# Will this change to a Trainium2 kernel pass its check?

The kernel runs 3 model parts in a row (retnet, t5enc, opt) on the 8 cores of one Trainium2 chip. It is written with Tile and Bass and kept as a source tree under src/, which a build step joins into one file. The check builds it, runs it in the instruction-level simulator with the race detector on, and compares the outputs with a reference. The source before the change passes.

## The change

~~~diff
--- a/src/common/handover.py
+++ b/src/common/handover.py
@@ -5,6 +5,7 @@
         self.arrival = None
     def give(self, block, b, c0=0, c1=OWN):
         self.arrival = block.gather((self.landing(b)[:, :, c0:c1], self.own(b)[:, c0:c1]), read=block.take())
+        return self.arrival
 class Output:
     def __init__(self, nc, ids, out):
         self.nc, self.ids, self.out = nc, ids, out
--- a/src/retnet/ffn.py
+++ b/src/retnet/ffn.py
@@ -24,17 +24,17 @@
     turn_rows(L, L.hr[b][:, 0], L.hid[b], "hidden")
 def share_hid(L, b):
     own, sibling = (rows(L.hr[b][:, slot]) for slot in range(2))
-    L.ffn_block.pair(sibling, own, L.ffn_block.take(), L.ffn_block.take())
+    L.arrival = L.ffn_block.pair(sibling, own, L.ffn_block.take(), L.ffn_block.take())
 def down_proj(L, b):
     pair = lambda k, i: (L.hr[b][:, k // NE, k % NE, :], L.wdn[k][:, :, i * P : (i + 1) * P])
     total = PartialSum(L, "d", NE, pair, "out")
     total.run()
     y = L.tile("yp", [P, PAIRS, 2, P])
     total.leave(y, L.x1[b])
-    L.ffn_block.scatter(L.parts[b], y, slice(0, 2), L.ffn_block.take(), L.ffn_block.take())
+    L.arrival = L.ffn_block.scatter(L.parts[b], y, slice(0, 2), L.ffn_block.take(), L.ffn_block.take())
 def finish(L, b):
     add_parts(L.nc, L.next.own(b), L.x1[b][:], L.parts[b])
-    L.next.give(L.rows_block, b)
+    L.arrival = L.next.give(L.rows_block, b)
 def store(L, b):
     L.output.store(b, L.next.landing(b))
 
--- a/src/retnet/outproj.py
+++ b/src/retnet/outproj.py
@@ -23,5 +23,5 @@
     if b in EARLY:
         L.mix_block.gather((L.x1r[b][:], L.x1s[b][:]))
     else:
-        L.ffn_block.gather((L.x1r[b][:], L.x1s[b][:]), read=L.ffn_block.take())
+        L.arrival = L.ffn_block.gather((L.x1r[b][:], L.x1s[b][:]), read=L.ffn_block.take())
 
--- a/src/retnet/steps.py
+++ b/src/retnet/steps.py
@@ -14,8 +14,7 @@
 qk5 gate4 M4 rope5 O0 v5 V5 X0 O1 s5 fade5 g5 G5 X1
 pv5 ln5 o2 gate5 r2 T5 close
 """
-FFN = "open_ffn m5 O3 X2 U0 X3 O4 H0 U1 X4 O5 X5 close"
-LAST = "open_rows U2 H1 D0 U3 H2 D1 F0 U4 H3 D2 F1 U5 H4 D3 F2"
+FFN = "open_ffn m5 O3 X2 U0 X3 O4 H0 U1 X4 O5 H1 X5 hold close"
 class RetNet(Layer):
     def __init__(self, program):
         super().__init__(program, "retnet", 0, PLACES, SETS)
@@ -56,6 +55,7 @@
     "T": attention.turn_mix, "m": attention.share_mix, "M": chain(attention.turn_mix, attention.share_mix),
     "o": outproj.project_mix, "r": outproj.residual, "O": chain(outproj.project_mix, outproj.residual),
     "X": outproj.send_x1, "U": chain(ffn.second_rms, ffn.up_proj, ffn.gelu),
+    "hold": lambda L: L.stream.hold(L.arrival),
     "H": chain(ffn.turn_hid, ffn.share_hid), "D": ffn.down_proj, "F": ffn.finish, "S": ffn.store,
 }
 
--- a/src/schedule.py
+++ b/src/schedule.py
@@ -7,9 +7,14 @@
 from src.t5enc import plan as t5enc_plan
 from src.t5enc import steps as t5enc
 RETNET_TO_T5ENC = (
-    ("t5enc", "load_bias load_up gains x0"), ("retnet", "H5 D4 F3"), ("t5enc", "x1"), ("retnet", "D5 F4"),
-    ("t5enc", "x2 kp0,0 r0 ke0,0"), ("retnet", "F5 close S0 S1 S2 S3"), ("t5enc", "q0,0 x3 k1,0 q1,0 x4 x5"),
-    ("retnet", "S4 S5"), ("t5enc", "load_gate load_out kp0,1 r1 ke0,1"),
+    ("t5enc", "tiles load_gains wk0"), ("retnet", "open_rows U2 D0 hold"), ("t5enc", "wk1"), ("retnet", "H2 hold"), ("t5enc", "wq0"),
+    ("retnet", "U3 D1 hold"), ("t5enc", "wq1"), ("retnet", "H3 F0 U4 D2 hold"), ("t5enc", "wv0"),
+    ("retnet", "H4 hold"), ("t5enc", "wv1"), ("retnet", "F1 U5"), ("t5enc", "gains x0"),
+    ("retnet", "H5 hold"), ("t5enc", "bias0"), ("retnet", "D3 hold"), ("t5enc", "bias1"),
+    ("retnet", "F2 D4 hold"), ("t5enc", "bias2"), ("retnet", "F3"), ("t5enc", "x1"),
+    ("retnet", "D5 hold"), ("t5enc", "bias3"), ("retnet", "F4"), ("t5enc", "x2 kp0,0 r0 ke0,0"),
+    ("retnet", "F5 hold close"), ("t5enc", "q0,0 x3 k1,0 q1,0 load_up load_out"),
+    ("retnet", "S0 S1 S2 S3"), ("t5enc", "x4 x5"), ("retnet", "S4 S5"), ("t5enc", "load_gate kp0,1 r1 ke0,1"),
 )
 keep_apart(
     retnet_plan.PLACES, "hr parts yp wdn wdn3 x1 x1_early",
@@ -26,8 +31,7 @@
     "rows xn_full w0 h m mix hid stats res1 bias mask eps bn mv rstd first_gb first_gb32 vrow vcol own_gb own_gb32")
 banks_apart(t5enc_plan.SETS, "down", opt_plan.SETS, "acc t")
 ORDER = (
-    ("retnet", "begin"), ("retnet", retnet.ATTENTION), ("t5enc", "load_kqv"), ("retnet", retnet.FFN),
-    ("t5enc", "tiles load_gains"), ("retnet", retnet.LAST),
+    ("retnet", "begin"), ("retnet", retnet.ATTENTION), ("retnet", retnet.FFN),
     *RETNET_TO_T5ENC,
     ("t5enc", t5enc.ATTENTION), ("t5enc", t5enc.FFN),
     *T5ENC_TO_OPT,
--- a/src/t5enc/loads.py
+++ b/src/t5enc/loads.py
@@ -2,10 +2,12 @@
 from src.common.hw import CORES, KT, OWN, P
 from src.common.stream import Load
 from src.t5enc.config import FT, T, ZW
-def _projection(L, name):
-    tile = L.tile(name.replace("_", ""), [P, KT, OWN])
-    setattr(L, name.replace("_", ""), tile)
-    return Load(name, tile, tile[:], L.ins[name][:, :].rearrange("(a p) n -> p a n", p=P))
+def load_projection(L, kind, part):
+    n = KT // 2
+    tile = L.tile(f"w{kind}", [P, n, OWN], slot=part)
+    getattr(L, f"w{kind}").tiles[part * n] = tile
+    src = L.ins[f"w_{kind}"][part * n * P : (part + 1) * n * P, :].rearrange("(a p) n -> p a n", p=P)
+    L.stream.load(Load(f"w_{kind}{part}", tile, tile[:], src))
 def _bias_window(L, h):
     pb = L.ins["pos_bias"]
     window = bass.AP(tensor=pb.tensor if hasattr(pb, "tensor") else pb, offset=h * (2 * T - 1), ap=[[1, P], [1, ZW]])
@@ -16,11 +18,9 @@
     L.stream.load(
         Load("g_a", L.gv, L.gv[:], L.ins["g_a"][:].rearrange("(a n) -> a n", n=P)),
         Load("g_m", L.gv2, L.gv2[:], L.ins["g_m"][:].rearrange("(a n) -> a n", a=1)))
-def load_kqv(L):
-    L.stream.load(_projection(L, "w_k"), _projection(L, "w_q"), _projection(L, "w_v"))
-def load_bias(L):
-    L.Z = L.tiles("Z", [P, ZW])
-    L.stream.load(*(_bias_window(L, h) for h in range(4)))
+def load_bias(L, h):
+    L.Z[h] = L.tile("Z", [P, ZW], slot=h)
+    L.stream.load(_bias_window(L, h))
 def load_output_weights(L):
     L.wo = L.tile("wo", [P, KT, OWN])
     L.stream.load(Load("w_o", L.wo, L.wo[:], L.ins["w_o"][:, :].rearrange("(i p) n -> p i n", p=P)))
--- a/src/t5enc/plan.py
+++ b/src/t5enc/plan.py
@@ -20,7 +20,7 @@
         ("hidall0", ALL_HALF, FT), ("gs", 4 * HALF, 2), ("us", 4 * HALF, 2), ("ge", 4 * HALF, 2), ("hid", 2 * HALF, 4)),
     lay(R4 + 45056, ("Rh", 4 * T), ("hidall1_last", ALL_HALF)),
     lay(R5, ("wg", 2 * KT * FT * P)),
-    lay(PROJ, ("wk", 2 * KT * OWN), ("wq", 2 * KT * OWN), ("wv", 2 * KT * OWN)),
+    lay(PROJ, ("wk", KT * OWN, 2), ("wq", KT * OWN, 2), ("wv", KT * OWN, 2)),
     lay(PROJ, ("x1all1", 2 * ALL_HALF)),
     lay(R6, ("x1all0", 2 * ALL_HALF)),
     lay(R7, ("junk", ROWS)),
--- a/src/t5enc/qkv.py
+++ b/src/t5enc/qkv.py
@@ -5,7 +5,7 @@
     weights = {"k": L.wk, "q": L.wq}[which]
     cols = slice(h * HALF, (h + 1) * HALF)
     mine = slice(pair * P, (pair + 1) * P)
-    return Sum(L, which, [P, HALF], KT, lambda kt: (weights[:, kt, mine], L.xT[:, kt, cols]), "acc")
+    return Sum(L, which, [P, HALF], KT, lambda kt: (weights[kt][:, mine], L.xT[:, kt, cols]), "acc")
 def _evacuate(L, which, ps, pair, h):
     {"k": _evacuate_k, "q": _evacuate_q}[which](L, ps, pair, h)
 def project_kq(L, which, pair, h):
@@ -23,6 +23,6 @@
         out=L.qT[:, pair, h * TH : (h + 1) * TH, ::-1], in0=ps[:].rearrange("p (a b) -> p a b", b=P), scalar=0.125,
         in1=L.R[:, h * HALF : (h + 1) * HALF].rearrange("p (a b) -> p a b", b=P), op0=ALU.mult, op1=ALU.mult)
 def project_v(L, tt):
-    total = Sum(L, "v", [P, OWN], KT, lambda kt: (L.xT[:, kt, tt * P : (tt + 1) * P], L.wv[:, kt, :]), "acc")
+    total = Sum(L, "v", [P, OWN], KT, lambda kt: (L.xT[:, kt, tt * P : (tt + 1) * P], L.wv[kt]), "acc")
     return total.chunks(4, 0.52, lambda ps: times_rows(L.nc, L.v[:, tt, :], ps[:], L.rstd[:, tt : tt + 1]))
 
--- a/src/t5enc/steps.py
+++ b/src/t5enc/steps.py
@@ -2,6 +2,7 @@
 from src.common.hw import CORES, F32, OWN, P
 from src.common.program import Layer
 from src.common.steps import Fillers
+from src.common.stream import Pieces
 from src.t5enc import attention, ffn, loads, outproj, qkv, start
 from src.t5enc.config import FT, HALF, PAIRS, T, TT
 from src.t5enc.down import down, late_rows
@@ -26,7 +27,8 @@
         super().__init__(program, "t5enc", 1, PLACES, SETS)
         self.fill = Fillers()
         self.u = attention.units(self)
-        self.early, self.PT, self.y1, self.sq, self.gu = {}, {}, {}, {}, {}
+        self.wk, self.wq, self.wv = (Pieces() for _ in range(3))
+        self.early, self.Z, self.PT, self.y1, self.sq, self.gu = {}, {}, {}, {}, {}, {}
     def inlet(self):
         self.x = self.tile("x", [P, CORES, TT, OWN])
         self.xs = self.tile("xs", [P, TT, OWN])
@@ -55,8 +57,8 @@
 STEPS = {
     "open_first": open_first, "open_second": open_second, "open_hidden": open_hidden, "open_rows": open_rows,
     "close": lambda L: L.exchange.close(),
-    "tiles": start.start_tiles, "load_gains": loads.load_gains, "load_kqv": loads.load_kqv,
-    "load_bias": loads.load_bias, "load_out": loads.load_output_weights, "load_up": loads.load_up,
+    "tiles": start.start_tiles, "load_gains": loads.load_gains, "bias": loads.load_bias,
+    **{f"w{kind}": lambda L, part, kind=kind: loads.load_projection(L, kind, part) for kind in "kqv"}, "load_out": loads.load_output_weights, "load_up": loads.load_up,
     "load_gate": loads.load_gate, "load_down": loads.load_down,
     "gains": start.turn_gains, "x": start.take, "r": start.statistics,
     "k": lambda L, pair, h: now(L, qkv.project_kq(L, "k", pair, h)),
~~~

## Review

The diff reorders RETNET_TO_T5ENC, cuts retnet.LAST and splits the t5enc loads, so the order and the keep_apart lists in src/schedule.py come first. Which tiles do the lists keep apart between retnet and t5enc?

~~~text
$ cat -n src/schedule.py | sed -n '1,60p'
1	from src.common.arena import banks_apart, keep_apart
2	from src.common.steps import run
3	from src.opt import plan as opt_plan
4	from src.opt import steps as opt
5	from src.retnet import plan as retnet_plan
6	from src.retnet import steps as retnet
7	from src.t5enc import plan as t5enc_plan
8	from src.t5enc import steps as t5enc
9	RETNET_TO_T5ENC = (
10	    ("t5enc", "load_bias load_up gains x0"), ("retnet", "H5 D4 F3"), ("t5enc", "x1"), ("retnet", "D5 F4"),
11	    ("t5enc", "x2 kp0,0 r0 ke0,0"), ("retnet", "F5 close S0 S1 S2 S3"), ("t5enc", "q0,0 x3 k1,0 q1,0 x4 x5"),
12	    ("retnet", "S4 S5"), ("t5enc", "load_gate load_out kp0,1 r1 ke0,1"),
13	)
14	keep_apart(
15	    retnet_plan.PLACES, "hr parts yp wdn wdn3 x1 x1_early",
16	    t5enc_plan.PLACES, "x xs xT wk wq wv Z kT qT v junk ones flip gv gv2 gT gT2 ms rstd hi lo")
17	banks_apart(retnet_plan.SETS, "out", t5enc_plan.SETS, "turned acc")
18	T5ENC_TO_OPT = (
19	    ("opt", "tiles vectors"), ("t5enc", t5enc.LAST), ("opt", "w_q w_k table columns0 columns1"),
20	    ("t5enc", "D0 D1 D2 hold_rows"), ("opt", "w_v w_o consts n0"), ("t5enc", "close"), ("opt", "open"),
21	    ("t5enc", "D3"), ("opt", "t0 n1"), ("t5enc", "D4"), ("opt", "t1 n2"), ("t5enc", "D5,0,2 D5,1,2"),
22	    ("opt", "t2 late_consts"),
23	)
24	keep_apart(
25	    t5enc_plan.PLACES, "hidall1 hidall1_last wd x1res yown late_rows more_rows last_rows", opt_plan.PLACES,
26	    "rows xn_full w0 h m mix hid stats res1 bias mask eps bn mv rstd first_gb first_gb32 vrow vcol own_gb own_gb32")
27	banks_apart(t5enc_plan.SETS, "down", opt_plan.SETS, "acc t")
28	ORDER = (
29	    ("retnet", "begin"), ("retnet", retnet.ATTENTION), ("t5enc", "load_kqv"), ("retnet", retnet.FFN),
30	    ("t5enc", "tiles load_gains"), ("retnet", retnet.LAST),
31	    *RETNET_TO_T5ENC,
32	    ("t5enc", t5enc.ATTENTION), ("t5enc", t5enc.FFN),
33	    *T5ENC_TO_OPT,
34	    ("opt", "plan finish close"),
35	)
36	def trace(layers):
37	    steps = {"retnet": retnet.STEPS, "t5enc": t5enc.STEPS, "opt": opt.STEPS}
38	    for name, order in ORDER:
39	        run(layers[name], order, steps[name])
~~~

Lines 14-16 of src/schedule.py keep wk, wq, wv, Z and other tiles apart from hr, parts, yp, wdn, wdn3, x1 and x1_early; the weights of load_up and load_out stand outside that list by these names. src/t5enc/plan.py is in the diff. At which offsets do wk, wq, wv, Z and the up and output weights lie, and who shares those bytes?

~~~text
$ cat -n src/t5enc/plan.py | sed -n '1,60p'
1	from src.common.arena import lay, plan
2	from src.common.floor import CONSTANTS, R1, R2, R3, R4, R5, R6, R7
3	from src.common.hw import CORES, D, KT, OWN, P
4	from src.t5enc.config import FT, HALF, PAIRS, T, TT, ZW
5	ALL_HALF = 2 * CORES * HALF
6	ROWS = 2 * D
7	PROJ = R5 + 20480
8	OWNED = R7 + 8256
9	PLACES = plan(
10	    lay(R1, ("x", TT * ROWS)),
11	    lay(R1, ("mixall", PAIRS * ALL_HALF, 2)),
12	    lay(R1, ("hidall1", ALL_HALF, FT - 1)),
13	    lay(R2, ("xT", 2 * KT * T)),
14	    lay(R2, ("wd", 2 * CORES * FT * OWN)),
15	    lay(R3, ("wu", 2 * KT * FT * P)),
16	    lay(R4,
17	        ("kT", 2 * PAIRS * T), ("qT", 2 * PAIRS * T), ("v", 2 * TT * OWN), ("Z", 2 * ZW, 4),
18	        ("SB", 4 * T, 3), ("P", 2 * T, 4), ("PT", 4 * TT * HALF, 2)),
19	    lay(R4,
20	        ("hidall0", ALL_HALF, FT), ("gs", 4 * HALF, 2), ("us", 4 * HALF, 2), ("ge", 4 * HALF, 2), ("hid", 2 * HALF, 4)),
21	    lay(R4 + 45056, ("Rh", 4 * T), ("hidall1_last", ALL_HALF)),
22	    lay(R5, ("wg", 2 * KT * FT * P)),
23	    lay(PROJ, ("wk", 2 * KT * OWN), ("wq", 2 * KT * OWN), ("wv", 2 * KT * OWN)),
24	    lay(PROJ, ("x1all1", 2 * ALL_HALF)),
25	    lay(R6, ("x1all0", 2 * ALL_HALF)),
26	    lay(R7, ("junk", ROWS)),
27	    lay(R7, ("wo", 2 * KT * OWN)),
28	    lay(R7 + ROWS, ("late_rows", ROWS)),
29	    lay(OWNED, ("xs", 2 * TT * OWN), ("x1res", 4 * T), ("mix", 2 * PAIRS * T), ("x1g", 4 * T), ("R", 4 * T)),
30	    lay(OWNED + 6144, ("yown", 2 * OWN, 4)),
31	    lay(OWNED + 9216, ("last_rows", ROWS // 2, 2), ("more_rows", ROWS)),
32	    lay(OWNED + 12288, ("ssall1", 4 * HALF)),
33	    lay(OWNED + 15360,
34	        ("sq", 2 * HALF, 2), ("flip", 2 * P), ("ones", 2 * P), ("gT", 4 * KT), ("gT2", 32), ("gv", 2 * P),
35	        ("gv2", 2 * OWN), ("ms", 32, 2), ("rstd", 32), ("newton", 32, 3), ("rstdh", 32), ("hi", 32, 2),
36	        ("lo", 32, 2), ("ssown", 4 * HALF), ("ssall0", 4 * HALF), ("nmax", 32, 4), ("rsum", 32, 4)),
37	    within=(0, CONSTANTS),
38	)
39	SETS = {"acc": (7, 6), "turned": (4, 5), "R": (3, 2), "down": (5, 6)}
~~~

The diff adds retnet hold steps between the t5enc loads. Where does src/retnet/plan.py place its tiles, and which constants, sets and slots does it give them?

~~~text
$ grep -rnE '.*' src/retnet/plan.py
1:from src.common.arena import lay, plan
2:from src.common.floor import CONSTANTS, R1, R3, R7
3:from src.common.hw import CORES, D, KT, OWN, P
4:from src.retnet.config import DK, DV, FIRST, H, LATER_WORDS, NB, NE, NJ, X1_WORDS
5:BLOCK_T = 2 * KT * P
6:MIX = 2 * H * NE * P
7:X1 = 2 * CORES * X1_WORDS
8:VALUES = 81920
9:TURNED = VALUES + 3 * X1
10:PROJ = TURNED + 24672
11:LATE = R7 - 5952
12:SCALARS = "bn mv ve negm rstd shift ss2 mse2 rs2".split()
13:PLACES = plan(
14:    lay(R1, ("own_rows", 1056), ("ones", 2 * P), ("ga8", 2 * OWN)),
15:    lay(R1 + 2048, ("xown", 2 * LATER_WORDS)),
16:    lay(R1 + 3 * MIX,
17:        ("xr", 3 * CORES * OWN * 2), ("cs", 2 * NB * P, 2), ("gap", 4 * NB * P), ("zero", 1024), ("squares", 1024)),
18:    lay(R1, ("mr", MIX, NB)),
19:    lay(R3, ("wo", 2 * H * NE * OWN), ("wup", 2 * CORES * NJ * DV)),
20:    lay(VALUES, ("V", 2 * DV, NB), ("qk", 8 * P, NB)),
21:    lay(VALUES, ("x1r", X1, 3)),
22:    lay(TURNED, ("xT", BLOCK_T, len(FIRST)), ("xall", 2 * CORES * LATER_WORDS)),
23:    lay(TURNED, ("wdn", BLOCK_T, 3), ("yp", 2 * D // 2, 2)),
24:    lay(TURNED + 4 * BLOCK_T + 2048, ("x1", 4 * OWN, NB - 2)),
25:    lay(PROJ,
26:        ("wq", 2 * KT * DK), ("wk", 2 * KT * DK), ("wv", 2 * KT * DV), ("wg", 2 * KT * DV),
27:        ("turn", 2 * NB * P, 2), ("rope", 8 * P, 4)),
28:    lay(PROJ, ("hr", 4 * DV, NB), ("parts", 6 * OWN, NB), ("x1r5", X1), ("hid", 2 * DV, 2)),
29:    lay(LATE,
30:        ("pT", 2 * NB * P, 2), ("mixg", 2 * DV, 2), *((name, 32, 2) for name in SCALARS),
31:        ("gaT", 64), ("own_cols", 32), ("sums", 64), ("ss", 32), ("ss_later", 32), ("mse", 32)),
32:    lay(R7, ("x1r_early", X1, 2), ("xs", 2 * NB * OWN), ("wdn3", BLOCK_T), ("x1_early", 4 * OWN, 2)),
33:    lay(R7 + 17472, ("fade", 4 * NB * P), ("sg", 2 * DV, 3)),
34:    lay(R7 + 23616,
35:        ("mixT", 2 * DV, 4), ("x1s", 2 * X1_WORDS, 3), ("x1b", 2 * OWN, 2), ("x1junk", 2 * OWN),
36:        ("rs", 32), ("rv", 32), ("leps", 32), ("mse16", 32)),
37:    within=(0, CONSTANTS),
38:)
39:SETS = {"any": tuple(range(8)), "out": (0, 1, 2, 3), "up": (4, 5), "hidden": (6, 7)}
~~~

Lines 26-27 of src/t5enc/plan.py place junk and wo both at R7, and the diff brings load_out forward to stand before the steps x4 and x5; retnet R7 tiles also lie there. Which lines create and write junk and statistics tiles in src/t5enc?

~~~text
$ grep -rnE 'junk|\.tile\(|tiles\(|release|L\.wo|"x1junk"|L\.Z' src/t5enc
src/t5enc/down.py:12:    own = L.tile("yown", [P, 2 * (q1 - q0)])
src/t5enc/down.py:41:    L.rows = {(TH, 0): L.tile("late_rows", block), (TH + 1, 0): L.tile("more_rows", block)}
src/t5enc/down.py:42:    L.rows |= {(TH + 2, part): tile for part, tile in enumerate(L.tiles("last_rows", half))}
src/t5enc/start.py:6:def start_tiles(L):
src/t5enc/start.py:8:    L.ones = L.tile("ones", [P, P])
src/t5enc/start.py:10:    L.flip = L.tile("flip", [P, P])
src/t5enc/start.py:12:    L.xT = L.tile("xT", [P, KT, T])
src/t5enc/start.py:13:    L.ss = L.tile("ms", [P, TT], F32, slot=0)
src/t5enc/start.py:14:    L.R = L.tile("R", [P, T], F32)
src/t5enc/start.py:15:    L.kT = L.tile("kT", [P, PAIRS, T])
src/t5enc/start.py:16:    L.qT = L.tile("qT", [P, PAIRS, TT, P])
src/t5enc/start.py:17:    L.v = L.tile("v", [P, TT, OWN])
src/t5enc/start.py:18:    L.rstd = L.tile("rstd", [P, TT], F32)
src/t5enc/start.py:29:    junk = L.tile("junk", [P, D // OWN, OWN])
src/t5enc/start.py:30:    square_sum(nc, junk[:], L.x[:, :, tt, :], L.ss[:, tt : tt + 1], D**-0.5)
src/t5enc/start.py:33:    ms = L.tile("ms", [P, TH], F32, slot=1)
src/t5enc/start.py:38:    hi, lo = (L.tile(name, [P, TH], slot=slot) for name in ("hi", "lo"))
src/t5enc/plan.py:26:    lay(R7, ("junk", ROWS)),
src/t5enc/steps.py:31:        self.x = self.tile("x", [P, CORES, TT, OWN])
src/t5enc/steps.py:32:        self.xs = self.tile("xs", [P, TT, OWN])
src/t5enc/steps.py:35:    L.mixown = L.tile("mix", [P, PAIRS, T])
src/t5enc/steps.py:36:    L.mixall = L.tiles("mixall", [P, PAIRS, CORES, HALF])
src/t5enc/steps.py:37:    L.x1g, L.x1res = (L.tile(name, [P, 2, T]) for name in ("x1g", "x1res"))
src/t5enc/steps.py:38:    L.x1all = [L.tile("x1all0", [P, 2, CORES, HALF])]
src/t5enc/steps.py:39:    L.ssall = [L.tile("ssall0", [CORES, 2, HALF])]
src/t5enc/steps.py:42:    L.Rh = L.tile("Rh", [P, T], F32)
src/t5enc/steps.py:44:    L.hidall = [[L.tile(name, [P, CORES, HALF], slot=j) for name, j in half] for half in places]
src/t5enc/steps.py:45:    L.x1all.append(L.tile("x1all1", [P, 2, CORES, HALF]))
src/t5enc/steps.py:46:    L.ssall.append(L.tile("ssall1", [CORES, 2, HALF]))
src/t5enc/outproj.py:9:        mixed = lambda p, r: (L.wo[:, 2 * r + p, m::2], L.mixall[half][:, p, r, :])
src/t5enc/outproj.py:23:    sq = L.sq[half, m] = L.tile("sq", [P, HALF], slot=m)
src/t5enc/outproj.py:29:    own = L.tile("ssown", [1, 2, HALF])
src/t5enc/outproj.py:39:    ms = L.tile("ms", [P, TH], F32, slot=1)
src/t5enc/outproj.py:41:    root = L.tile("rstdh", [P, TH], F32)
src/t5enc/attention.py:20:            neg, nmax = L.tile("SB", [P, T], F32), L.tile("nmax", [P, 1], F32)
src/t5enc/attention.py:21:            bias = cut(L.Z[2 * self.pair + a][:, lo : lo + T])
src/t5enc/attention.py:29:            p, rsum = L.tile("P", [P, T]), L.tile("rsum", [P, 1], F32)
src/t5enc/attention.py:39:            L.PT[self.pair, self.side] = L.tile("PT", [P, 2, TT, HALF], slot=self.pair)
src/t5enc/ffn.py:19:    gs, ge, us = (L.tile(name, [P, HALF], F32) for name in ("gs", "ge", "us"))
src/t5enc/ffn.py:23:    hid = L.tile("hid", [P, HALF])
(49 lines in all)
~~~

The step x is bound to start.take in src/t5enc/steps.py. What does src/t5enc/start.py do in take, statistics and start_tiles?

~~~text
$ cat -n src/t5enc/start.py | sed -n '1,60p'
1	from src.common.consts import flipped_identity
2	from src.common.hw import D, F32, KT, OWN, P
3	from src.common.norms import mean_square, rsqrt_pow, split, square_sum
4	from src.common.pe import times_gains, turned, vector_columns
5	from src.t5enc.config import EPS, HALF, PAIRS, T, TH, TT
6	def start_tiles(L):
7	    nc = L.nc
8	    L.ones = L.tile("ones", [P, P])
9	    nc.vector.memset(L.ones[:], 1.0)
10	    L.flip = L.tile("flip", [P, P])
11	    flipped_identity(nc, L.flip, L.ones)
12	    L.xT = L.tile("xT", [P, KT, T])
13	    L.ss = L.tile("ms", [P, TT], F32, slot=0)
14	    L.R = L.tile("R", [P, T], F32)
15	    L.kT = L.tile("kT", [P, PAIRS, T])
16	    L.qT = L.tile("qT", [P, PAIRS, TT, P])
17	    L.v = L.tile("v", [P, TT, OWN])
18	    L.rstd = L.tile("rstd", [P, TT], F32)
19	def turn_gains(L):
20	    L.gT = vector_columns(L, "gT", L.gv, "acc")
21	    L.gT2 = vector_columns(L, "gT2", L.gv2, "acc")
22	def take(L, tt):
23	    nc, n = L.nc, KT // 2
24	    for part in range(2):
25	        pieces = [L.x[:, kt // 2, tt, kt % 2 * P : (kt % 2 + 1) * P] for kt in range(part * n, (part + 1) * n)]
26	        ps = turned(L, pieces, "turned")
27	        kts = slice(part * n, (part + 1) * n)
28	        times_gains(nc, L.xT[:, kts, tt * P : (tt + 1) * P], ps[:], L.gT[:, kts])
29	    junk = L.tile("junk", [P, D // OWN, OWN])
30	    square_sum(nc, junk[:], L.x[:, :, tt, :], L.ss[:, tt : tt + 1], D**-0.5)
31	def statistics(L, h):
32	    nc, cols = L.nc, slice(h * TH, (h + 1) * TH)
33	    ms = L.tile("ms", [P, TH], F32, slot=1)
34	    mean_square(nc, ms[:], L.ss[:, cols], EPS, 1.0)
35	    rsqrt_pow(nc, L.rstd[:, cols], ms[:], L.minus_half)
36	    spread(L, split_rstd(L, L.rstd[:, cols], h), L.R[:, h * HALF : (h + 1) * HALF], "R")
37	def split_rstd(L, rstd, slot=0):
38	    hi, lo = (L.tile(name, [P, TH], slot=slot) for name in ("hi", "lo"))
39	    split(L.nc, hi[:], lo[:], rstd)
40	    return hi, lo
41	def spread(L, pair, out, bank):
42	    nc = L.nc
43	    ps = L.bank("R", [P, TH, P], F32, bank)
44	    for i in range(TH):
45	        for n, part in enumerate(pair):
46	            column = part[:, i : i + 1].broadcast_to([P, P])
47	            nc.tensor.matmul(ps[:, i, :], column, L.ident[:], start=n == 0, stop=n == 1)
48	    nc.scalar.copy(out, ps[:].rearrange("p a b -> p (a b)"))
~~~

src/t5enc/start.py lines 29-30 give every step x a new junk tile and pass it to square_sum, and plan.py lines 26-27 start junk and wo at the same R7; with load_out before x4 and x5 the order of owners becomes wo, then junk. What is Layer.tile in src/common/program.py?

~~~text
$ grep -rnE '.*' src/common/program.py
1:from src.common.arena import Arena
2:from src.common.consts import Constants
3:from src.common.exchange import Exchange
4:from src.common.handover import Output
5:from src.common.routes import Ids
6:from src.common.stream import Stream
7:class Program:
8:    def __init__(self, tc, ins, outs, stack):
9:        self.tc, self.nc, self.ins, self.outs = tc, tc.nc, ins, outs
10:        self.arena = Arena(tc, stack)
11:        self.stream = Stream(tc)
12:        self.exchange = Exchange(tc)
13:        self.ids = Ids(tc.nc)
14:        self.consts = Constants(tc.nc, self.arena)
15:class Layer:
16:    def __init__(self, program, name, index, places, sets=None):
17:        self.tc, self.nc = program.tc, program.nc
18:        self.stream, self.exchange, self.ids = program.stream, program.exchange, program.ids
19:        self.ins = {k[len(name) + 1 :]: v for k, v in program.ins.items() if k.startswith(name + "_")}
20:        self.output = Output(program.nc, program.ids, program.outs[index])
21:        self.ident, self.minus_half = program.consts.ident, program.consts.minus_half
22:        self.window = program.arena.window(places, sets)
23:        self.tile, self.tiles, self.bank = self.window.tile, self.window.tiles, self.window.bank
24:        self.next = None
~~~

The order of owners at R7 also depends on the arena that src/t5enc/plan.py line 1 imports. What do lay, plan and keep_apart in src/common/arena.py do with places that share bytes?

~~~text
$ grep -rnE '.*' src/common/arena.py
1:from math import prod
2:from typing import NamedTuple
3:import concourse.bass as bass
4:from concourse import mybir
5:from src.common.hw import BF, F32
6:SBUF_BYTES = 212832
7:BANKS, BANK_BYTES = 8, 2048
8:GRAIN = 32
9:class Place(NamedTuple):
10:    at: int
11:    size: int
12:    slots: int
13:def lay(at, *rows):
14:    places = {}
15:    for name, size, *slots in rows:
16:        size = -(-size // GRAIN) * GRAIN
17:        places[name] = Place(at, size, slots[0] if slots else 1)
18:        at += size * places[name].slots
19:    return places
20:def plan(*floors, within=(0, SBUF_BYTES)):
21:    table = {}
22:    for floor in floors:
23:        clash = table.keys() & floor.keys()
24:        assert not clash, f"placed twice: {sorted(clash)}"
25:        table |= floor
26:    for name, p in table.items():
27:        assert within[0] <= p.at and p.at + p.size * p.slots <= within[1], f"{name} is outside of {within}"
28:    return table
29:def keep_apart(held, held_names, early, early_names):
30:    for old in held_names.split():
31:        for new in early_names.split():
32:            a, b = held[old], early[new]
33:            apart = a.at + a.size * a.slots <= b.at or b.at + b.size * b.slots <= a.at
34:            assert apart, f"{new} is filled while {old} is held"
35:def banks_apart(held, held_sets, early, early_sets):
36:    taken = {bank for name in held_sets.split() for bank in held[name]}
37:    for name in early_sets.split():
38:        assert not taken & {*early[name]}, f"{name} shares banks with {held_sets}"
39:class Arena:
40:    def __init__(self, tc, stack):
(73 lines in all)
~~~

Lines 29-34 of src/common/arena.py assert only that listed names of two layers do not overlap, so junk against wo inside t5enc is not examined by keep_apart; Layer.tile is window.tile by src/common/program.py line 23. What does the rest of the arena do when a new tile overlaps a live one?

~~~text
$ cat -n src/common/arena.py | sed -n '39,73p'
39	class Arena:
40	    def __init__(self, tc, stack):
41	        self.sbuf = stack.enter_context(tc.tile_pool(name="arena", bufs=1))
42	        self.psum = stack.enter_context(tc.tile_pool(name="banks", bufs=1, space=bass.MemoryType.PSUM))
43	        self.serial = 0
44	    def label(self, name):
45	        self.serial += 1
46	        return f"{name}_{self.serial}"
47	    def window(self, places, sets=None):
48	        return Window(self, places, sets or {})
49	class Window:
50	    def __init__(self, arena, places, sets):
51	        self.arena, self.places, self.sets = arena, places, sets
52	        self.turns = dict.fromkeys([*places, *sets], 0)
53	    def tile(self, name, shape, dtype=BF, slot=None, skip=0):
54	        place = self.places[name]
55	        size = prod(shape[1:]) * mybir.dt.size(dtype) + skip
56	        assert size <= place.size, f"{name}: {size} bytes do not fit in {place.size}"
57	        if slot is None:
58	            slot = self.turns[name] % place.slots
59	            self.turns[name] += 1
60	        assert 0 <= slot < place.slots, f"{name} has no slot {slot}"
61	        label = self.arena.label(name)
62	        return self.arena.sbuf.tile(shape, dtype, name=label, tag=label, offset=place.at + slot * place.size + skip)
63	    def tiles(self, name, shape, dtype=BF):
64	        return [self.tile(name, shape, dtype, slot=i) for i in range(self.places[name].slots)]
65	    def bank(self, name, shape, dtype=F32, at="any"):
66	        if isinstance(at, str):
67	            banks, turn = self.sets[at], self.turns[at]
68	            self.turns[at] += 1
69	            at = banks[turn % len(banks)]
70	        banks = -(-prod(shape[1:]) * mybir.dt.size(dtype) // BANK_BYTES)
71	        assert 0 <= at <= BANKS - banks, f"{name} reaches behind the last bank"
72	        label = self.arena.label(f"ps_{name}")
73	        return self.arena.psum.tile(shape, dtype, name=label, tag=label, offset=at * BANK_BYTES)
~~~

Lines 53-62 of src/common/arena.py hand each tile a fresh tag and the fixed offset of its place, without a release or an overlap test, so the tile pool of the library decides. What do the pages say of tiles at an explicit offset that overlap?

~~~text
$ grep -rnE 'overlap|offset=|[Rr]eleas.*tile|tile.*release|deadlock|cycle of|stale' docs
(library or docs, not printed)
~~~

The grep in docs/ pointed to docs/trainium-docs/programming-models/02-tile.md lines 29 and 48-50: tiles with explicit offsets may overlap, and such a tile's first write waits for the last use of tiles written earlier there. What happens by that page to an earlier tile that is used again after the later one is written, as wo is when junk is written by x4?

~~~text
$ cat -n docs/trainium-docs/programming-models/02-tile.md | sed -n '40,75p'
(library or docs, not printed)
~~~

The other side is whether wo is loaded by load_out at once or deferred by the stream that the hold step also uses. The diff names L.stream.load and L.stream.hold. When does src/common/stream.py issue a load, and on which queue?

~~~text
$ cat -n src/common/stream.py | sed -n '1,70p'
1	from contextlib import contextmanager
2	from itertools import groupby
3	from typing import NamedTuple
4	from src.common.order import after_all
5	LANES = {"bulk": 12, "paced": 3, "pool": 2}
6	LANDED = 16
7	class Load(NamedTuple):
8	    name: str
9	    tile: object
10	    out: object
11	    src: object
12	    queue: str = "sync"
13	class Pieces:
14	    def __init__(self, tiles=None):
15	        self.tiles = tiles or {}
16	    def __getitem__(self, k):
17	        first = max(n for n in self.tiles if n <= k)
18	        return self.tiles[first][:, k - first]
19	class Batch:
20	    def __init__(self, stream, lane, done):
21	        self.stream, self.lane, self.done = stream, lane, done
22	        self.counts, self.landed = {}, {}
23	    def issue(self, load):
24	        queue = getattr(self.stream.nc, load.queue)
25	        sem = self.stream.next_semaphore("pool" if load.queue == "gpsimd" else self.lane)
26	        count = self.counts.get(sem, 0)
27	        if count:
28	            queue.wait_ge(sem, count)
29	        queue.dma_start(out=load.out, in_=load.src).then_inc(sem, LANDED)
30	        self.counts[sem] = count + LANDED
31	        self.landed[load.name] = sem, self.counts[sem]
32	        self.done.setdefault(self.landed[load.name], []).extend([] if load.tile is None else [load.tile])
33	    def wait(self, engine, name):
34	        engine.wait_ge(*self.landed[name])
35	class Stream:
36	    def __init__(self, tc):
37	        self.tc, self.nc = tc, tc.nc
38	        self.rings = {lane: [tc.alloc_semaphore(f"{lane}{i}") for i in range(n)] for lane, n in LANES.items()}
39	        self.turns = dict.fromkeys(LANES, 0)
40	        self.held, self.counted = [], {}
41	    def hold(self, *instructions):
42	        self.held += instructions
43	    def next_semaphore(self, lane):
44	        ring, turn = self.rings[lane], self.turns[lane]
45	        self.turns[lane] += 1
46	        return ring[turn % len(ring)]
47	    @contextmanager
48	    def section(self, name, done=None, lane="bulk"):
49	        done = {} if done is None else done
50	        with self.tc.tile_critical(name=name, done=done) as marker:
51	            batch = Batch(self, lane, done)
52	            batch.marker = marker
53	            yield batch
54	        self.counted |= dict.fromkeys((sem.num for sem in batch.counts), marker)
55	    def load(self, *loads, lane="bulk", after=()):
56	        for _, group in groupby(loads, key=lambda one: id(one.tile)):
57	            group = list(group)
58	            with self.section(f"load_{group[0].name}", lane=lane) as batch:
59	                for one in group:
60	                    batch.issue(one)
61	            held, self.held, after = [*after, *self.held], [], ()
62	            after_all(self.tc, batch.marker, held, "held back for the exchanges beside it")
63	        return batch.marker
~~~

02-tile.md line 48 answers: the first write of a tile placed with offset= waits for the last use of tiles written earlier on its bytes. src/common/stream.py lines 55-63 issue a load inside its own section when called. Does square_sum write its junk operand, and which lines use L.ss, L.wo and mixall, so that the wait on wo closes a cycle?

~~~text
$ grep -rnE 'def square_sum|accum_out|L\.ss\b|L\.wo\b|L\.mixall|L\.rstd\b|load_out|D, .*=|KT.* = |^def (mean_square|rsqrt_pow)|^ATTENTION|^[a-z0-9, ]+r1 ' src
src/retnet/steps.py:9:ATTENTION = """
src/retnet/outproj.py:7:    L.o_ps[b] = product(L, "o", [P, OWN], [(L.mr[b][:, h, j, :], L.wo[:, h, j, :]) for h, j in tiles])
src/retnet/start_pe.py:12:g6,0 own g6,1 g6,2 t3 v6,0 t4 v6,1 t5 v6,2 g7,0 r0 g7,1 g7,2 v7,0 r1 v7,1 v7,2
src/retnet/loads.py:37:    L.wo = L.tile("wo", [P, H, NE, OWN])
src/retnet/loads.py:47:        Load("w_o", L.wo, L.wo[:], w_o), Load("w_up", L.wup, L.wup[:], w_up), *map(w_down, (3, 0, 1, 2)),
src/schedule.py:12:    ("retnet", "S4 S5"), ("t5enc", "load_gate load_out kp0,1 r1 ke0,1"),
src/common/attention.py:18:        out=out, in0=scores, in1=bias, scale=scale, scalar=3.0e38, op0=ALU.add, op1=ALU.min, accum_out=nmax)
src/common/attention.py:20:    return nc.scalar.activation(out, negated, ACT.Exp, bias=nmax, scale=-1.0, accum_out=sums)
src/common/norms.py:2:def square_sum(nc, junk, src, total, scale=1.0):
src/common/norms.py:3:    return nc.scalar.activation(junk, src, ACT.Square, scale=scale, accum_out=total)
src/common/norms.py:4:def mean_square(nc, out, sums, eps, factor=1.0 / D):
src/common/norms.py:12:def rsqrt_pow(nc, out, x, minus_half):
src/common/hw.py:7:KT = D // P
src/opt/sums.py:42:            nc.vector.scalar_tensor_tensor(out, res[:], 1.0, get(2), ALU.mult, ALU.add, accum_out=accum)
src/t5enc/start.py:13:    L.ss = L.tile("ms", [P, TT], F32, slot=0)
src/t5enc/start.py:18:    L.rstd = L.tile("rstd", [P, TT], F32)
src/t5enc/start.py:30:    square_sum(nc, junk[:], L.x[:, :, tt, :], L.ss[:, tt : tt + 1], D**-0.5)
src/t5enc/start.py:34:    mean_square(nc, ms[:], L.ss[:, cols], EPS, 1.0)
src/t5enc/start.py:35:    rsqrt_pow(nc, L.rstd[:, cols], ms[:], L.minus_half)
src/t5enc/start.py:36:    spread(L, split_rstd(L, L.rstd[:, cols], h), L.R[:, h * HALF : (h + 1) * HALF], "R")
src/t5enc/steps.py:9:ATTENTION = """
src/t5enc/steps.py:36:    L.mixall = L.tiles("mixall", [P, PAIRS, CORES, HALF])
src/t5enc/steps.py:40:    L.exchange.open([*L.mixall, L.x1all[0], L.ssall[0]], sems=7)
src/t5enc/steps.py:59:    "load_bias": loads.load_bias, "load_out": loads.load_output_weights, "load_up": loads.load_up,
src/t5enc/outproj.py:9:        mixed = lambda p, r: (L.wo[:, 2 * r + p, m::2], L.mixall[half][:, p, r, :])
src/t5enc/outproj.py:26:def square_sums(L, half, bank):
src/t5enc/attention.py:67:    L.mixed = L.exchange.block.gather((L.mixall[side][:, pair], own))
src/t5enc/loads.py:24:def load_output_weights(L):
src/t5enc/loads.py:25:    L.wo = L.tile("wo", [P, KT, OWN])
src/t5enc/loads.py:26:    L.stream.load(Load("w_o", L.wo, L.wo[:], L.ins["w_o"][:, :].rearrange("(i p) n -> p i n", p=P)))
src/t5enc/qkv.py:27:    return total.chunks(4, 0.52, lambda ps: times_rows(L.nc, L.v[:, tt, :], ps[:], L.rstd[:, tt : tt + 1]))
~~~

The last lines show square_sum writing junk by nc.scalar.activation (src/common/norms.py lines 2-3) and outproj.py line 9 reading L.wo together with L.mixall. Questions about the exchange blocks, the holds, semaphore rings and R5 neighbours remain open. Does the check end in the cycle through junk and wo at R7?

## Verdict

1. The change moves load_out from after x4 and x5 (src/schedule.py lines 11-12) to before them; it also splits loads and adds holds.
2. src/t5enc/plan.py lines 26-27 start junk and wo at the same R7. Each step x makes a new junk tile (start.py lines 29-30), and square_sum writes it on the scalar engine (src/common/norms.py lines 2-3). src/common/arena.py line 62 gives both tiles a fixed offset; 02-tile.md line 48 makes a first write wait for the last use of tiles written earlier there.
3. Before, wo was loaded after the junk of x5, so it waited for finished squares.
4. Now wo is written before the junk of x4 and x5. The junk of x4 waits for the last use of wo, the matmul product at src/t5enc/outproj.py line 9, which also reads mixall. mixall lies at R1 on the bytes of x (plan.py lines 10-11), so its first write waits for the reads of x, among them the square of x4 that stands waiting. The same activation fills L.ss, from which statistics makes rstd. The wait closes on itself.
5. keep_apart (src/common/arena.py lines 29-34) compares named places of two layers and sees nothing here.
6. Open: the order of the new holds against the exchange blocks, the lane semaphores and the banks were not closed by lines read. They weigh less than the cycle, which likely stops the build as a deadlock.

Forecast: deadlock.

## The check

~~~text
tile_stack_retnet_t5enc_opt.py: 51 modules, 2382 lines
E   concourse.bass_interp.DeadlockException: Deadlock detected!
E   Tile junk_343_3964 (needed by I-3965, InstActivation from src/common/norms.py:3) is waiting for a slot of tag 'junk_343' (without tag= or offset=, a tile's tag is its name) of pool 'arena' (bufs=1); live tiles on the bytes of that tag's free slots: wo_340_3935.
E   Tile wd_552_5016 (needed by I-17121, InstRemoteWaitInc from src/common/stream.py:50) is waiting for a slot of tag 'wd_552' (without tag= or offset=, a tile's tag is its name) of pool 'arena' (bufs=1); live tiles on the bytes of that tag's free slots: xT_254_2066.
E   If tiles on the same bytes must be live at the same time, give one of them other bytes, for example with offset= or a larger ring window.
Core 0 deadlocked waiting for tile slot junk_343_3964 (space=SB, bytes=524288, tag=Some("junk_343_arena_95")) in I-3965
Core 0 deadlocked waiting for tile slot wd_552_5016 (space=SB, bytes=2621440, tag=Some("wd_552_arena_95")) in I-17121
(cores stuck: [0]; every core's waits and its program are in check.log)
1 failed
~~~

## Finding the cause

The output answers yes: junk_343 waits for wo_340, live on its bytes, and wd_552 waits behind xT_254. The diff was printed without the joined result, so the exact lines of RETNET_TO_T5ENC are needed. In which lines of src/schedule.py now stand load_out, x4, x5 and load_gate?

~~~text
$ cat -n src/schedule.py | sed -n '8,24p'
8	from src.t5enc import steps as t5enc
9	RETNET_TO_T5ENC = (
10	    ("t5enc", "tiles load_gains wk0"), ("retnet", "open_rows U2 D0 hold"), ("t5enc", "wk1"), ("retnet", "H2 hold"), ("t5enc", "wq0"),
11	    ("retnet", "U3 D1 hold"), ("t5enc", "wq1"), ("retnet", "H3 F0 U4 D2 hold"), ("t5enc", "wv0"),
12	    ("retnet", "H4 hold"), ("t5enc", "wv1"), ("retnet", "F1 U5"), ("t5enc", "gains x0"),
13	    ("retnet", "H5 hold"), ("t5enc", "bias0"), ("retnet", "D3 hold"), ("t5enc", "bias1"),
14	    ("retnet", "F2 D4 hold"), ("t5enc", "bias2"), ("retnet", "F3"), ("t5enc", "x1"),
15	    ("retnet", "D5 hold"), ("t5enc", "bias3"), ("retnet", "F4"), ("t5enc", "x2 kp0,0 r0 ke0,0"),
16	    ("retnet", "F5 hold close"), ("t5enc", "q0,0 x3 k1,0 q1,0 load_up load_out"),
17	    ("retnet", "S0 S1 S2 S3"), ("t5enc", "x4 x5"), ("retnet", "S4 S5"), ("t5enc", "load_gate kp0,1 r1 ke0,1"),
18	)
19	keep_apart(
20	    retnet_plan.PLACES, "hr parts yp wdn wdn3 x1 x1_early",
21	    t5enc_plan.PLACES, "x xs xT wk wq wv Z kT qT v junk ones flip gv gv2 gT gT2 ms rstd hi lo")
22	banks_apart(retnet_plan.SETS, "out", t5enc_plan.SETS, "turned acc")
23	T5ENC_TO_OPT = (
24	    ("opt", "tiles vectors"), ("t5enc", t5enc.LAST), ("opt", "w_q w_k table columns0 columns1"),
~~~

The message names wo_340 and wd_552 as holders and waiters. Which other lines of check.log name waits on wo, junk, wd or xT, and does any waiter there stand outside this one cycle?

~~~text
$ grep -rnE 'waiting for|live tiles|wo_340|junk_343|junk_3' check.log
3:Core 0, ins I-3987, InstActivation from src/common/norms.py:3 deadlocked waiting for instruction I-3965, InstActivation from src/common/norms.py:3 to start in instruction I-3987
4:Core 0, ins I-4015, InstTensorScalarPtr from src/common/norms.py:5 deadlocked waiting for instruction I-3987, InstActivation from src/common/norms.py:3 to complete in instruction I-4015
5:Core 0, ins I-4015, InstTensorScalarPtr from src/common/norms.py:5 deadlocked waiting for instruction I-3965, InstActivation from src/common/norms.py:3 to complete in instruction I-4015
6:Core 0, ins I-4016, InstTensorTensor from src/common/norms.py:15 deadlocked waiting for instruction I-4015, InstTensorScalarPtr from src/common/norms.py:5 to complete in instruction I-4016
7:Core 0, ins I-4019, InstTensorCopy from src/common/norms.py:32 deadlocked waiting for instruction I-4016, InstTensorTensor from src/common/norms.py:15 to complete in instruction I-4019
8:Core 0, ins I-4019, InstTensorCopy from src/common/norms.py:32 deadlocked waiting for instruction I-4015, InstTensorScalarPtr from src/common/norms.py:5 to start in instruction I-4019
9:Core 0, ins I-4020, InstTensorTensor from src/common/norms.py:33 deadlocked waiting for instruction I-4016, InstTensorTensor from src/common/norms.py:15 to complete in instruction I-4020
10:Core 0, ins I-4020, InstTensorTensor from src/common/norms.py:33 deadlocked waiting for instruction I-4019, InstTensorCopy from src/common/norms.py:32 to complete in instruction I-4020
11:Core 0, ins I-4022, InstMatmult from src/t5enc/start.py:47 deadlocked waiting for instruction I-4019, InstTensorCopy from src/common/norms.py:32 to complete in instruction I-4022
12:Core 0, ins I-4023, InstMatmult from src/t5enc/start.py:47 deadlocked waiting for instruction I-4020, InstTensorTensor from src/common/norms.py:33 to complete in instruction I-4023
13:Core 0, ins I-4023, InstMatmult from src/t5enc/start.py:47 deadlocked waiting for instruction I-4022, InstMatmult from src/t5enc/start.py:47 to start in instruction I-4023
14:Core 0, ins I-4024, InstMatmult from src/t5enc/start.py:47 deadlocked waiting for instruction I-4019, InstTensorCopy from src/common/norms.py:32 to complete in instruction I-4024
15:Core 0, ins I-4024, InstMatmult from src/t5enc/start.py:47 deadlocked waiting for instruction I-4023, InstMatmult from src/t5enc/start.py:47 to start in instruction I-4024
16:Core 0, ins I-4025, InstMatmult from src/t5enc/start.py:47 deadlocked waiting for instruction I-4020, InstTensorTensor from src/common/norms.py:33 to complete in instruction I-4025
17:Core 0, ins I-4025, InstMatmult from src/t5enc/start.py:47 deadlocked waiting for instruction I-4023, InstMatmult from src/t5enc/start.py:47 to start in instruction I-4025
18:Core 0, ins I-4025, InstMatmult from src/t5enc/start.py:47 deadlocked waiting for instruction I-4024, InstMatmult from src/t5enc/start.py:47 to start in instruction I-4025
[cut]
~~~

The schedule lines answer: line 16 of src/schedule.py ends with load_out, line 17 holds x4 and x5, and load_gate follows S4 S5. In check.log the printed waits all trace to I-3965 and I-3987, the two squares. Does placing load_out directly after x5 let the kernel build and pass?

The message names junk_343, the first write of I-3965 at src/common/norms.py line 3, waiting for wo_340 on its bytes. Both tiles start at R7 (src/t5enc/plan.py lines 26-27). The change put load_out at the end of src/schedule.py line 16, before x4 and x5 at line 17. So wo is written before the junk of x4, and that junk waits for the last use of wo, the product at src/t5enc/outproj.py line 9. That product needs mixall, whose place at R1 overlaps x. The printed lines of check.log show the statistics waiting, directly or through one another, on the squares I-3965 and I-3987. wd_552 waits behind xT_254, which likely is still held only by that blocked work.

~~~diff
--- a/src/schedule.py
+++ b/src/schedule.py
@@ -13,8 +13,8 @@
     ("retnet", "H5 hold"), ("t5enc", "bias0"), ("retnet", "D3 hold"), ("t5enc", "bias1"),
     ("retnet", "F2 D4 hold"), ("t5enc", "bias2"), ("retnet", "F3"), ("t5enc", "x1"),
     ("retnet", "D5 hold"), ("t5enc", "bias3"), ("retnet", "F4"), ("t5enc", "x2 kp0,0 r0 ke0,0"),
-    ("retnet", "F5 hold close"), ("t5enc", "q0,0 x3 k1,0 q1,0 load_up load_out"),
-    ("retnet", "S0 S1 S2 S3"), ("t5enc", "x4 x5"), ("retnet", "S4 S5"), ("t5enc", "load_gate kp0,1 r1 ke0,1"),
+    ("retnet", "F5 hold close"), ("t5enc", "q0,0 x3 k1,0 q1,0 load_up"),
+    ("retnet", "S0 S1 S2 S3"), ("t5enc", "x4 x5 load_out"), ("retnet", "S4 S5"), ("t5enc", "load_gate kp0,1 r1 ke0,1"),
 )
 keep_apart(
     retnet_plan.PLACES, "hr parts yp wdn wdn3 x1 x1_early",
~~~

The build will likely finish, because wo then waits for the junk of x5 and no junk comes after it. The kernel likely passes; the holds against the exchange blocks and the lane semaphores were not followed to the end and remain the risk.

~~~text
tile_stack_retnet_t5enc_opt.py: 51 modules, 2382 lines
Relative error of output 0 in the simulator: 4.563e-03
Relative error of output 1 in the simulator: 6.275e-03
Relative error of output 2 in the simulator: 7.922e-03
1 passed
~~~

## Why

In src/t5enc/plan.py, wo and junk both start at R7. The change ran load_out before x4 and x5 in src/schedule.py. By 02-tile.md, the first write to a tile placed with offset= is held until tiles written earlier on its bytes are used for the last time. The junk written by a square at src/common/norms.py line 3 therefore waited for wo, still to be read by the product at src/t5enc/outproj.py line 9. Tile's scheduler reported junk_343 waiting with wo_340 live. That product also reads mixall, placed on the bytes of x, which the square reads; the runs do not isolate this path. The second run moved only load_out, to directly after x5, and passed.

Here, loading wo before x4 and x5 deadlocked the build, while loading it after x5 held, both in the source before the change and in the passing version.

Read before the verdict: src/schedule.py:1-60, src/t5enc/plan.py:1-60, src/t5enc/start.py:1-60, src/common/arena.py:39-73, docs/trainium-docs/programming-models/02-tile.md:40-75, src/common/stream.py:1-70.
